# Will this change to a Trainium2 kernel pass its check?

The kernel runs 3 model parts in a row (gemma1b, dsv2, olmo1) on the 8 cores of one Trainium2 chip. It is written with Tile and Bass and kept as a source tree under src/, which a build step joins into one file. The check builds it, runs it in the instruction-level simulator with the race detector on, and compares the outputs with a reference. The source before the change passes.

## The change

~~~diff
--- a/src/olmo1/config.py
+++ b/src/olmo1/config.py
@@ -1,4 +1,4 @@
 BATCH, D, PAIRS = 48, 2048, 96
 SCALE = 0.088388348
-CHUNK = 16
+CHUNK, PLACES = 16, 4
 
--- a/src/olmo1/inputs.py
+++ b/src/olmo1/inputs.py
@@ -1,8 +1,8 @@
 from src.common.stream import tiles
-from src.olmo1.config import CHUNK
+from src.olmo1.config import CHUNK, PLACES
 def load_keys(k, chunk, after):
     h, b = divmod(CHUNK * chunk, 48)
-    k.m["keys", chunk] = k.stream.load(k.sb["o_keys"][:, chunk % 2], k.ins["olmo1_k_past"][b : b + CHUNK, h, :, :].rearrange("b s e -> s b e"), after)
+    k.m["keys", chunk] = k.stream.load(k.sb["o_keys"][:, chunk % PLACES], k.ins["olmo1_k_past"][b : b + CHUNK, h, :, :].rearrange("b s e -> s b e"), after)
 def load_projection(k, i, k0, k1, after):
     out, name = k.sb["o_w"][:, k0:k1, 256 * i : 256 * i + 256], "qkv"[i]
     k.m.setdefault(("o_w", i), []).append(k.stream.load(out, tiles(k.ins[f"olmo1_w_{name}"], k0, k1), after))
--- a/src/olmo1/keys.py
+++ b/src/olmo1/keys.py
@@ -1,10 +1,10 @@
 from src.common.ops import act_copy, copy, turn
-from src.olmo1.config import CHUNK
+from src.olmo1.config import CHUNK, PLACES
 def turn_half(k, chunk, part, bank, on_act):
     sb = k.sb
     k.pe.wait(k.m["keys", chunk], k.banks.free[bank])
     for i in range(8):
-        t = turn(k, k.banks.turn(bank, 128, 128, 128 * i), sb["o_keys"][:, chunk % 2, 8 * part + i, :], k.c["ident"], mark=i == 7)
+        t = turn(k, k.banks.turn(bank, 128, 128, 128 * i), sb["o_keys"][:, chunk % PLACES, 8 * part + i, :], k.c["ident"], mark=i == 7)
     k.m["keys read", chunk] = t
     pair = CHUNK * chunk + 8 * part
     out, src = sb["o_kT"][:, pair : pair + 8, :].rearrange("p a s -> p (a s)"), k.banks.turn(bank, 128, 1024)
--- a/src/olmo1/plan.py
+++ b/src/olmo1/plan.py
@@ -3,7 +3,7 @@
     row = k.sb.row
     row("B", 0, ("o_kT", [128, 96, 128], BF), ("o_w", [128, 16, 768], BF))
     row("B", 24576 + 8192, ("y2_all", [48, 8, 256], BF))
-    row("C", 0, ("o_keys", [128, 2, 16, 128], BF))
+    row("C", 0, ("o_keys", [128, 4, 16, 128], BF))
     at = row("C", 0, ("o_v0", [128, 64, 128], BF), ("y1T", [128, 8, 2, 48], BF), ("o_c", [128, 16, 48], BF), ("o_sq", [128, 16, 48], BF),
              ("o_mix", [128, 8, 2, 48], BF))
     assert at <= 22656
--- a/src/schedule.py
+++ b/src/schedule.py
@@ -91,9 +91,7 @@
     d_inputs.load_tiles(k, "w_lift", 0, 4)
     d_inputs.load_tiles(k, "w_o", 0, 16)
     d_inputs.pad(k, done)
-    for name, tiles in (("gate", (0, 4, 8, 12)), ("up", (0, 4))):
-        for k0 in tiles:
-            d_inputs.load_up(k, name, k0, k0 + 4, done)
+    d_inputs.load_up(k, "gate", 0, 4, done)
 UP = ((0, 2), (1, 3))
 def gemma1b_down(k, g, banks=(0, 1, 2)):
     for c in range(3):
@@ -113,13 +111,12 @@
     act_tables.use(k, "exp")
     gemma1b_down(k, 1, (7, 4, 5))
     fold.fold_lift(k)
-    late(0), late(1)
+    late(0), late(1), late(2)
     finish.start(k, 0, 7)
-    late(2)
+    late(3)
     finish.end(k, 0, 4)
-    late(3)
+    late(4)
     finish.send(k, 0, 5)
-    late(4)
     finish.start(k, 1, 6)
     late(5)
     finish.end(k, 1, 7)
@@ -144,8 +141,12 @@
 def turn_keys(k, banks, *halves):
     for n in halves:
         o_keys.turn_half(k, n // 2, n % 2, banks[n % 2], n % 2 == 1)
-        if n % 2 and n // 2 < 4:
-            o_inputs.load_keys(k, n // 2 + 2, k.m["keys read", n // 2])
+def stream_for_mlp(k):
+    for name, first in (("gate", 4), ("up", 0)):
+        for k0 in range(first, 16, 4):
+            d_inputs.load_up(k, name, k0, k0 + 4, k.m["yr", 0])
+    d_inputs.load_down(k, k.m["folded"])
+    k.m["kT free"] = k.m["up done", 2]
 def dsv2_attention(k):
     project.latents(k, 0, 4)
     project.rotate_keys(k, 0, 3)
@@ -156,15 +157,13 @@
     project.rotate_keys(k, 1, 3)
     queries(k, 1, (5, 6, 7))
     finish.rows(k, 1, (0, 1))
-    for k0 in (8, 12):
-        d_inputs.load_up(k, "up", k0, k0 + 4, k.m["kvT", 1])
-    d_inputs.load_down(k, k.m["folded"])
-    k.m["kT free"] = k.m["up done", 2]
     lift_half(k, 0, (4, 5, 2, 3))
     d_attend.scores(k, 0, 0, 6)
     d_attend.scores(k, 0, 1, 7)
     d_attend.softmax(k, 0, (6, 7))
     lift_half(k, 1, (4, 5, 0, 1))
+    for chunk, free in ((0, k.m["query", 1, 1]), (1, k.m["query", 1, 1]), (2, [k.m["kn", 1, 1], k.m["d_v", 1]])):
+        o_inputs.load_keys(k, chunk, free)
     d_attend.turn_probs(k, 0, 0, 2)
     d_attend.turn_probs(k, 0, 1, 3)
     d_attend.mix(k, 0, 0, 6)
@@ -172,6 +171,7 @@
     d_attend.scores(k, 1, 0, 4)
     d_attend.scores(k, 1, 1, 5)
     d_attend.softmax(k, 1, (4, 5))
+    turn_keys(k, (0, 1), 0)
     finish.start(k, 2, 0)
     finish.end(k, 2, 1)
     d_attend.turn_probs(k, 1, 0, 2)
@@ -179,27 +179,26 @@
     d_attend.mix(k, 1, 0, 6)
     d_attend.mix(k, 1, 1, 7)
     finish.rows(k, 2, (0, 1))
-    for c in (0, 1):
-        o_inputs.load_keys(k, c, [k.m["query", 1, 1], k.m["down", 2]])
-    warm(k, 6, 2)
+    turn_keys(k, (2, 3), 1, 2, 3)
     d_out.w_o(k, 0, 4)
     d_out.residual(k, 0, 4)
-    turn_keys(k, (6, 7), 0)
+    turn_keys(k, (6, 7), 4)
     d_out.send(k, 0, 0)
     d_out.w_o(k, 1, 5)
+    for chunk in (3, 4, 5):
+        o_inputs.load_keys(k, chunk, k.m["d_out", 1] if chunk == 3 else k.m["keys read", chunk - 4])
     d_out.residual(k, 1, 5)
-    turn_keys(k, (6, 7), 1)
+    turn_keys(k, (6, 7), 5)
     d_out.send(k, 1, 1)
-    turn_keys(k, (6, 7), 2, 3)
+    turn_keys(k, (6, 7), 6, 7)
     o_project.prepare(k)
     d_mlp.zero_rows(k)
 def stream_for_olmo1(k):
     for i in range(3):
         for k0 in (0, 8):
-            o_inputs.load_projection(k, i, k0, k0 + 8, k.m["xg", 0] if i + k0 == 0 else ())
-    free = [k.m["d_out", 1], k.m["xg", 1]]
+            o_inputs.load_projection(k, i, k0, k0 + 8, ())
     for part in (2, 3, 4):
-        o_inputs.load_values(k, part, free)
+        o_inputs.load_values(k, part, k.m["keys read", part] if part < 4 else ())
 def dsv2_mlp_and_olmo1(k):
     up = lambda g, j: d_mlp.up_tile(k, g, j, UP[j % 2])
     def down(g, *quads, banks=(0, 1, 2, 3)):
@@ -212,14 +211,16 @@
     d_mlp.act(k, 0)
     up(1, 0)
     down(0, 0, 1, 2, 3, banks=(4, 5, 6, 7))
-    turn_keys(k, (4, 5), 4, 5)
+    turn_keys(k, (4, 5), 8, 9)
     up(1, 1)
-    turn_keys(k, (4, 5), 6, 7)
+    turn_keys(k, (4, 5), 10, 11)
     up(1, 2)
     d_mlp.finish(k, 0, 6)
     o_project.send(k)
     up(1, 3)
-    turn_keys(k, (4, 5), 8, 9)
+    for part in (0, 1):
+        o_inputs.load_values(k, part, k.m["keys read", part + 4])
+    o_inputs.load_wo(k, k.m["y1b", 0])
     up(1, 4)
     up(1, 5)
     d_mlp.act(k, 1)
@@ -232,14 +233,9 @@
         o_project.project(k, i, 5)
     o_project.token_scales(k, 4)
     down(1, 2, 3)
-    turn_keys(k, (6, 7), 10)
+    o_inputs.load_values(k, 5, k.m["d_y", 1].read)
     o_project.rotate(k, 4, 5)
-    turn_keys(k, (6, 7), 11)
     up(2, 1)
-    for part in (0, 1):
-        o_inputs.load_values(k, part, k.m["keys read", 5])
-    o_inputs.load_wo(k, k.m["y1b", 0])
-    o_inputs.load_values(k, 5, k.m["d_y", 1].read)
     o_attend.scores(k, 0, 96, 4)
     up(2, 2)
     o_attend.turn_scores(k, 4, 5, 6)
@@ -266,6 +262,7 @@
     gemma1b_out(k)
     stream_for_dsv2(k)
     gemma1b_mlp(k)
+    stream_for_mlp(k)
     dsv2_attention(k)
     stream_for_olmo1(k)
     dsv2_mlp_and_olmo1(k)
~~~

## Review

Nothing has been printed yet beyond the diff, whose largest part reorders src/schedule.py. This look, taken from the hunks at lines 91 to 171 there, asks in which order the unchanged source issues the loads, the late steps and finish, and which marks each load waits on.

~~~text
$ cat -n src/schedule.py | sed -n '60,139p'
60	    qkv.turn_rotated(k, "k", 2, 0)
61	    qkv.rotate(k, "q", 1, 0)
62	    qkv.turn_rotated(k, "q", 0, 1)
63	    qkv.values(k, 1)
64	    qkv.project(k, "v", 2)
65	    inputs.load_up(k, "w_up", 6, 9, k.pe.last)
66	    attend.scores(k, 0, 2)
67	    qkv.turn_rotated(k, "q", 1, 0)
68	    attend.scores(k, 1, 3)
69	    attend.softmax(k, (2, 3))
70	    qkv.values(k, 2)
71	    turn_x.own_x(k, 6)
72	    inputs.load_down(k, 0, 2, k.pe.last)
73	    attend.turn_probs(k, 0, 4)
74	    attend.turn_probs(k, 1, 5)
75	    attend.mix(k, 7)
76	def gemma1b_out(k):
77	    consts.turn_gains(k, 6)
78	    fold.turn_tables(k, 7)
79	    warm(k, 8, 5)
80	    d_inputs.load_kv(k, [k.m["mix"], k.m["kr", "q", 1], k.m["xo"]])
81	    d_inputs.load_tiles(k, "w_q", 0, 4)
82	    out.w_o(k, 0)
83	    for g in range(3):
84	        out.residual(k, g, (1, 6, 7)[g], 0)
85	    act_tables.use(k, "gelu")
86	def stream_for_dsv2(k):
87	    done = [k.m["x1", 2], k.m["y_attn"]]
88	    d_inputs.load_tiles(k, "w_q", 4, 10, k.m["hT", 0])
89	    inputs.load_down(k, 2, 7)
90	    d_inputs.load_tiles(k, "w_q", 10, 16)
91	    d_inputs.load_tiles(k, "w_lift", 0, 4)
92	    d_inputs.load_tiles(k, "w_o", 0, 16)
93	    d_inputs.pad(k, done)
94	    for name, tiles in (("gate", (0, 4, 8, 12)), ("up", (0, 4))):
95	        for k0 in tiles:
96	            d_inputs.load_up(k, name, k0, k0 + 4, done)
97	UP = ((0, 2), (1, 3))
98	def gemma1b_down(k, g, banks=(0, 1, 2)):
99	    for c in range(3):
100	        mlp.down_part(k, g, c, banks[c], c == 1)
101	def gemma1b_mlp(k):
102	    up = lambda g, j: mlp.up_tile(k, g, j, UP[j % 2])
103	    late = lambda j: mlp.late_tile(k, 2, j, UP[j % 2])
104	    for j in range(7):
105	        up(0, j)
106	        for i in {1: (0, 1), 2: (2, 3), 3: (4, 5), 4: (6, 7), 5: (8,)}.get(j, ()):
107	            fold.fold_tile(k, "wkv", i)
108	    for j in range(7):
109	        up(1, j)
110	        if j > 1:
111	            fold.fold_tile(k, "wq", 2 * j - 4), fold.fold_tile(k, "wq", min(2 * j - 3, 8))
112	    gemma1b_down(k, 0, (4, 5, 6))
113	    act_tables.use(k, "exp")
114	    gemma1b_down(k, 1, (7, 4, 5))
115	    fold.fold_lift(k)
116	    late(0), late(1)
117	    finish.start(k, 0, 7)
118	    late(2)
119	    finish.end(k, 0, 4)
120	    late(3)
121	    finish.send(k, 0, 5)
122	    late(4)
123	    finish.start(k, 1, 6)
124	    late(5)
125	    finish.end(k, 1, 7)
126	    late(6)
127	    finish.send(k, 1, 4)
128	    act_tables.use(k, "gelu")
129	    mlp.late_act(k, 2)
130	    act_tables.use(k, "exp")
131	def queries(k, g, banks):
132	    for part, bank in zip((2, 0, 1), banks):
133	        project.query_tile(k, g, part, bank)
134	    project.rotate_queries(k, g, banks[0])
135	def lift_half(k, g, banks):
136	    a, b, c, d = banks
137	    lift.latent_squares(k, g)
138	    lift.keys(k, g, 0, a)
139	    lift.keys(k, g, 1, b)
~~~

The diff enlarges o_keys in row C of src/olmo1/plan.py from two to four places. This look, taken from the row calls in that hunk, asks which tensors the olmo1 and gemma1b plans place in rows by name and offset.

~~~text
$ grep -rnE 'row\(|def row|assert at|^ {8,}.*\], (BF|F32|FP)' src
src/olmo1/plan.py:4:    row("B", 0, ("o_kT", [128, 96, 128], BF), ("o_w", [128, 16, 768], BF))
src/olmo1/plan.py:5:    row("B", 24576 + 8192, ("y2_all", [48, 8, 256], BF))
src/olmo1/plan.py:6:    row("C", 0, ("o_keys", [128, 2, 16, 128], BF))
src/olmo1/plan.py:7:    at = row("C", 0, ("o_v0", [128, 64, 128], BF), ("y1T", [128, 8, 2, 48], BF), ("o_c", [128, 16, 48], BF), ("o_sq", [128, 16, 48], BF),
src/olmo1/plan.py:8:             ("o_mix", [128, 8, 2, 48], BF))
src/olmo1/plan.py:9:    assert at <= 22656
src/olmo1/plan.py:10:    row("D", 36864, ("o_v1", [128, 16, 128], BF))
src/olmo1/plan.py:11:    at = row("D", 46272, ("o_v2", [128, 16, 128], BF), ("o_wo", [128, 16, 256], BF))
src/olmo1/plan.py:12:    assert at == 58560
src/olmo1/plan.py:13:    at = row("D", 40960, ("o_e", [96, 128], F32), ("o_p", [96, 128], BF), ("o_pT", [128, 96], BF), ("o_qk", [128, 4, 48], BF),
src/olmo1/plan.py:14:             ("o_vT", [128, 96], F32), ("o_q", [128, 96], BF), ("o_qxk", [128, 96], F32))
src/olmo1/plan.py:15:    assert at <= 43712
src/olmo1/plan.py:16:    row("D", 25600, ("o_cg", [128, 16, 48], BF))
src/olmo1/plan.py:17:    row("D", 31232, ("o_s", [128, 96], F32))
src/olmo1/out.py:12:def rows(k, bank):
src/main.py:30:    nc.sync.dma_start(out=outs[1][0:128, :], in_=row("y1_all0"))
src/main.py:31:    nc.sync.dma_start(out=outs[2][:, :], in_=row("y2_all"))
src/main.py:32:    nc.sync.dma_start(out=outs[1][128:256, :], in_=row("y1_all1"))
src/gemma1b/turn_x.py:21:        sb.tiny("x_ssq", [128, 3], F32)
src/gemma1b/plan.py:6:    row("A", 0, ("x_tok", [128, 3, 1152], BF), ("xT", [128, 9, 384], BF), ("w_k", [128, 9, 256], BF), ("w_v", [128, 9, 256], BF),
src/gemma1b/plan.py:7:        ("w_q", [128, 9, 256], BF), ("w_o", [128, 8, 1152], BF))
src/gemma1b/plan.py:8:    row("B", 0, ("w_gate", [128, KT * FF + PAD], BF), ("w_up", [128, KT * FF + PAD], BF), ("w_down", [128, 7, 1152], BF))
src/gemma1b/plan.py:9:    row("C", 22656, ("junk", [128, 3, 1152], BF), ("x48", [48, 1152], BF))
src/gemma1b/plan.py:10:    at = row("D", 0, ("mask", [128, 2, 384], BF), ("cos", [128, 3, 128], BF), ("sin", [128, 3, 128], BF), ("head_gains", [1, 512], BF),
src/gemma1b/plan.py:11:             ("ck", [128, 3, 256], F32), ("sk", [128, 3, 256], F32), ("cq", [128, 2, 256], F32), ("sq", [128, 2, 256], F32),
src/gemma1b/plan.py:12:             ("kT", [128, 2, 384], BF), ("qT", [128, 2, 192], BF), ("v", [128, 3, 256], BF), ("t1", [128, 2, 256], F32),
src/gemma1b/plan.py:13:             ("t2", [128, 2, 256], F32), ("kr", [128, 2, 256], BF), ("prob", [128, 2, 384], F32), ("probn", [128, 2, 384], BF),
src/gemma1b/plan.py:14:             ("probT", [128, 3, 192], BF))
src/gemma1b/plan.py:15:    at = row("D", at, ("mix_src", [128, 8, 2, 24], BF), ("mix", [128, 8, 2, 24], BF), ("cos_q", [128, 2, 128], BF), ("sin_q", [128, 2, 128], BF))
src/gemma1b/plan.py:16:    assert at <= 32768
src/gemma1b/plan.py:17:    at = row("D", 32768, ("xo", [128, KT, OWN], BF), ("x1", [128, KT, OWN], F32))
src/gemma1b/plan.py:19:        at = row("D", at, (f"nsq{slot}", [128, KT, EACH], BF), (f"yg{slot}", [128, KT, EACH], F32), (f"x1g{slot}", [128, KT, EACH], F32))
src/gemma1b/plan.py:21:        at = row("D", at, (f"h_src{g}", [128, KT, EACH], BF), (f"yr_src{g}", [128, KT + 2, EACH], BF))
src/gemma1b/plan.py:22:    at = row("D", at, ("y0_tok", [16, 1152], BF))
src/gemma1b/plan.py:23:    assert at <= 43712
src/gemma1b/plan.py:25:        row("D", BLOCK * g, (f"hT{g}", [128, 8, KT, EACH], BF), (f"hid{g}", [128, 7, 128], BF), (f"y_src{g}", [128, 8, KT, EACH], BF),
src/gemma1b/plan.py:26:            (f"y_dst{g}", [128, 8, KT, EACH], BF))
src/gemma1b/plan.py:27:    row("D", BLOCK * 2 + 2304 + 1792, ("gate2", [128, 7, 128], BF))
src/gemma1b/plan.py:28:    row("D", BLOCK * GROUPS, ("act1", [128, 2, 128], BF))
src/gemma1b/finish.py:27:def rows(k, g, banks):
(73 lines in all)
~~~

The printed rows put o_keys and o_v0 both at byte 0 of C, o_v1 at 36864 and o_v2 at 46272 of D, while a gemma1b row of D is asserted to end by 43712; the row calls of dsv2 were not shown, and lines 60 to 139 gave the load order and marks down to line 130. This look asks in which file dsv2 may place its tensors.

~~~text
$ wc -l src/*
    1 src/NAME
  206 src/build.py
    3 src/common/act_tables.py
   37 src/common/arena.py
   10 src/common/banks.py
   71 src/common/consts.py
   28 src/common/exchange.py
   17 src/common/finished.py
   34 src/common/kit.py
   29 src/common/lanes.py
   23 src/common/norms.py
   28 src/common/ops.py
   23 src/common/softmax.py
   16 src/common/stream.py
    7 src/common/warm.py
   32 src/dsv2/attend.py
    9 src/dsv2/config.py
   42 src/dsv2/fold.py
   31 src/dsv2/inputs.py
   37 src/dsv2/lift.py
   56 src/dsv2/mlp.py
   47 src/dsv2/out.py
   29 src/dsv2/plan.py
   53 src/dsv2/project.py
    9 src/dsv2/rows.py
   39 src/gemma1b/attend.py
    9 src/gemma1b/config.py
   38 src/gemma1b/finish.py
   48 src/gemma1b/inputs.py
   61 src/gemma1b/mlp.py
   43 src/gemma1b/out.py
   28 src/gemma1b/plan.py
   57 src/gemma1b/qkv.py
   18 src/gemma1b/tables.py
   45 src/gemma1b/turn_x.py
   32 src/main.py
   57 src/olmo1/attend.py
    3 src/olmo1/config.py
   14 src/olmo1/inputs.py
   14 src/olmo1/keys.py
   19 src/olmo1/out.py
   17 src/olmo1/plan.py
   46 src/olmo1/project.py
  275 src/schedule.py
 1741 total
~~~

The diff drops the wait on d_out and xg from the values loads and passes an empty wait for part 4. This look, from the load_values calls of the diff, asks which tile each part of load_values fills and which mark the loads leave behind.

~~~text
$ cat -n src/olmo1/inputs.py | sed -n '1,40p'
1	from src.common.stream import tiles
2	from src.olmo1.config import CHUNK
3	def load_keys(k, chunk, after):
4	    h, b = divmod(CHUNK * chunk, 48)
5	    k.m["keys", chunk] = k.stream.load(k.sb["o_keys"][:, chunk % 2], k.ins["olmo1_k_past"][b : b + CHUNK, h, :, :].rearrange("b s e -> s b e"), after)
6	def load_projection(k, i, k0, k1, after):
7	    out, name = k.sb["o_w"][:, k0:k1, 256 * i : 256 * i + 256], "qkv"[i]
8	    k.m.setdefault(("o_w", i), []).append(k.stream.load(out, tiles(k.ins[f"olmo1_w_{name}"], k0, k1), after))
9	def load_values(k, part, after):
10	    h, b = divmod(CHUNK * part, 48)
11	    out = k.sb["o_v0"][:, CHUNK * part : CHUNK * part + CHUNK, :] if part < 4 else k.sb[f"o_v{part - 3}"][:]
12	    k.m.setdefault("o_v", []).append(k.stream.load(out, k.ins["olmo1_v_past"][b : b + CHUNK, h, :, :].rearrange("b s e -> s b e"), after))
13	def load_wo(k, after):
14	    k.m["o_wo"] = k.stream.load(k.sb["o_wo"][:], tiles(k.ins["olmo1_w_o"], 0, 16), after)
~~~

Lines 60 to 139 of src/schedule.py stopped before the rest of the hunks. This look, from those hunks at lines 144 to 266, asks in which order finish.rows, the attention, the olmo1 loads and the start of the MLP stand.

~~~text
$ cat -n src/schedule.py | sed -n '140,219p'
140	    lift.latent_scales(k, g, c)
141	    lift.values(k, g, d)
142	    lift.scale_keys(k, g, 0, a)
143	    lift.scale_keys(k, g, 1, b)
144	def turn_keys(k, banks, *halves):
145	    for n in halves:
146	        o_keys.turn_half(k, n // 2, n % 2, banks[n % 2], n % 2 == 1)
147	        if n % 2 and n // 2 < 4:
148	            o_inputs.load_keys(k, n // 2 + 2, k.m["keys read", n // 2])
149	def dsv2_attention(k):
150	    project.latents(k, 0, 4)
151	    project.rotate_keys(k, 0, 3)
152	    queries(k, 0, (5, 6, 7))
153	    gemma1b_down(k, 2)
154	    finish.rows(k, 0, (3, 4))
155	    project.latents(k, 1, 4)
156	    project.rotate_keys(k, 1, 3)
157	    queries(k, 1, (5, 6, 7))
158	    finish.rows(k, 1, (0, 1))
159	    for k0 in (8, 12):
160	        d_inputs.load_up(k, "up", k0, k0 + 4, k.m["kvT", 1])
161	    d_inputs.load_down(k, k.m["folded"])
162	    k.m["kT free"] = k.m["up done", 2]
163	    lift_half(k, 0, (4, 5, 2, 3))
164	    d_attend.scores(k, 0, 0, 6)
165	    d_attend.scores(k, 0, 1, 7)
166	    d_attend.softmax(k, 0, (6, 7))
167	    lift_half(k, 1, (4, 5, 0, 1))
168	    d_attend.turn_probs(k, 0, 0, 2)
169	    d_attend.turn_probs(k, 0, 1, 3)
170	    d_attend.mix(k, 0, 0, 6)
171	    d_attend.mix(k, 0, 1, 7)
172	    d_attend.scores(k, 1, 0, 4)
173	    d_attend.scores(k, 1, 1, 5)
174	    d_attend.softmax(k, 1, (4, 5))
175	    finish.start(k, 2, 0)
176	    finish.end(k, 2, 1)
177	    d_attend.turn_probs(k, 1, 0, 2)
178	    d_attend.turn_probs(k, 1, 1, 3)
179	    d_attend.mix(k, 1, 0, 6)
180	    d_attend.mix(k, 1, 1, 7)
181	    finish.rows(k, 2, (0, 1))
182	    for c in (0, 1):
183	        o_inputs.load_keys(k, c, [k.m["query", 1, 1], k.m["down", 2]])
184	    warm(k, 6, 2)
185	    d_out.w_o(k, 0, 4)
186	    d_out.residual(k, 0, 4)
187	    turn_keys(k, (6, 7), 0)
188	    d_out.send(k, 0, 0)
189	    d_out.w_o(k, 1, 5)
190	    d_out.residual(k, 1, 5)
191	    turn_keys(k, (6, 7), 1)
192	    d_out.send(k, 1, 1)
193	    turn_keys(k, (6, 7), 2, 3)
194	    o_project.prepare(k)
195	    d_mlp.zero_rows(k)
196	def stream_for_olmo1(k):
197	    for i in range(3):
198	        for k0 in (0, 8):
199	            o_inputs.load_projection(k, i, k0, k0 + 8, k.m["xg", 0] if i + k0 == 0 else ())
200	    free = [k.m["d_out", 1], k.m["xg", 1]]
201	    for part in (2, 3, 4):
202	        o_inputs.load_values(k, part, free)
203	def dsv2_mlp_and_olmo1(k):
204	    up = lambda g, j: d_mlp.up_tile(k, g, j, UP[j % 2])
205	    def down(g, *quads, banks=(0, 1, 2, 3)):
206	        for n in quads:
207	            d_mlp.down(k, g, n // 2, n % 2, banks[n], n % 2 == 1)
208	    d_out.token_scales(k, 0, 5)
209	    act_tables.use(k, "silu")
210	    for j in range(6):
211	        up(0, j)
212	    d_mlp.act(k, 0)
213	    up(1, 0)
214	    down(0, 0, 1, 2, 3, banks=(4, 5, 6, 7))
215	    turn_keys(k, (4, 5), 4, 5)
216	    up(1, 1)
217	    turn_keys(k, (4, 5), 6, 7)
218	    up(1, 2)
219	    d_mlp.finish(k, 0, 6)
~~~

Inputs lines 9 to 12 put part 4 in o_v1, D 36864, and part 5 in o_v2. Hazards: o_v1 loses d_out and xg; early o_keys loads may hit tenants of C, and moved gate or up loads the tenants of their own bytes; banks 0, 2 and 3 take key turns; queue waits may block. From the finish calls, this look asks which gemma1b tensors in D finish reads and which marks follow.

~~~text
$ cat -n src/gemma1b/finish.py | sed -n '1,38p'
1	from src.common.kit import ALU, F32, I32
2	from src.common.norms import squares, token_scale
3	from src.common.ops import act_copy, tt, turn
4	from src.gemma1b.config import EACH, KT
5	from src.gemma1b.mlp import total
6	from src.gemma1b.out import norm_end, norm_start, own
7	def start(k, g, bank):
8	    y, ready = total(k, g, bank)
9	    k.banks.free[bank] = norm_start(k, g, y, ready, k.g["g_m2"])
10	def y0_of(k, g):
11	    return k.sb[f"yr_src{g}"][:, 0:9, :]
12	def end(k, g, bank):
13	    sb, y = k.sb, y0_of(k, g)
14	    a = norm_end(k, g, bank)
15	    k.dve.wait(a)
16	    k.m["y0b", g] = k.m["norm free", g % 2] = tt(k.dve, y, sb[f"yg{g % 2}"][:], sb["x1"][:, :, own(g)], ALU.add)
17	    if g < 2:
18	        k.m["y0 sq", g] = squares(k, y, k.m["y0b", g], sb[f"nsq{g % 2}"][:])
19	def send(k, g, bank):
20	    sb, src = k.sb, k.sb[f"yr_src{g}"]
21	    ones = [sb["twos"][:] if kt < 7 else sb["ones"][:] for kt in range(KT)]
22	    ready = [k.m["y0 sq", g], k.m["twos"]]
23	    scale = src.bitcast(F32)[:].rearrange("p a b -> p (a b)")[:, 72:88]
24	    a = k.m["norm free", g % 2] = token_scale(k, sb[f"nsq{g % 2}"][:], ready, scale, 2048, bank, ones)
25	    k.m["yr", g] = k.exchange.gather(sb[f"yr{g}"].bitcast(I32)[:].rearrange("p r a b -> p r (a b)"), src.bitcast(I32)[:].rearrange("p a b -> p (a b)"),
26	                                      "R p f -> S p R f", after=[a, k.m["y0b", g]])
27	def rows(k, g, banks):
28	    sb, done, before = k.sb, [], k.m.get("y0 read")
29	    k.pe.wait(k.m["y0b", g])
30	    for b, k0, k1 in ((banks[0], 0, 5), (banks[1], 5, 9)):
31	        k.pe.wait(k.banks.free[b])
32	        for kt in range(k0, k1):
33	            t = turn(k, k.banks.turn(b, EACH, 128, 128 * (kt - k0)), y0_of(k, g)[:, kt, :], k.c["ident"], mark=kt == k1 - 1)
34	        k.act.wait(t, before)
35	        e = k.banks.free[b] = act_copy(k, sb["y0_tok"][:, 128 * k0 : 128 * k1], k.banks.turn(b, EACH, 128 * (k1 - k0)))
36	        done.append(e)
37	    k.m["y0_rows", g] = k.exchange.gather(k.out_rows[g][:, :, :], sb["y0_tok"][:], "R p f -> S R p f", after=done)
38	    k.m["y0 read"] = k.m["y0_rows", g].read
~~~

The listing shows src/dsv2/plan.py with 29 lines, and its row calls did not appear in the first grep, so the dsv2 tenants of C, B and D are still unknown. This look asks which dsv2 tensors lie in C from 0 to 16384, and which lie in D near o_v1.

~~~text
$ cat -n src/dsv2/plan.py | sed -n '1,29p'
1	from src.common.kit import BF, F32
2	from src.dsv2.config import FF, GROUPS, PAD
3	def place(k):
4	    row = k.sb.row
5	    row("C", 0, ("d_wq", [128, 9, 384], BF), ("d_wkv", [128, 9, 192], BF), ("d_lift", [128, 4, 512], BF), ("d_wo", [128, 16, 256], BF),
6	        ("d_down", [128, 6, 2048], BF))
7	    row("C", 27264, ("d_wq_raw", [128, 16, 384], BF), ("d_wkv_raw", [128, 16, 192], BF))
8	    row("A", 0, ("d_gate", [128, 16 * FF + PAD], BF), ("d_up", [128, 16 * FF + PAD], BF))
9	    at = row("D", 43712, *((f"yr{h}", [128, 8, 11, 16], BF) for h in (0, 1)),
10	             *((f"kvT{h}", [128, 512], BF) for h in (0, 1)), *((f"kv_src{h}", [128, 64], BF) for h in (0, 1)),
11	             *((f"k_raw{h}", [128, 128], BF) for h in (0, 1)))
12	    at = row("D", at, ("qn", [128, 2, 256], BF), ("q_raw", [128, 256], BF), ("q_rot", [128, 256], BF), ("d_t1", [128, 128], F32),
13	        ("d_t2", [128, 128], F32), ("d_cosT", [128, 256], BF), ("d_sinT", [128, 256], BF), ("d_mix_src", [128, 2, 128], BF),
14	        ("k_rot", [128, 256], BF), ("kn", [128, 2, 256], BF), ("fold", [128, 384], F32))
15	    assert k.sb.at["fold"] == 58304 and at <= 60096
16	    row("D", 60096, ("x2", [128, 2, 256], F32))
17	    row("D", 0, ("lat_sq0", [128, 4, 128], BF), ("lat_r0", [128, 128], F32), ("d_prob0", [128, 2, 128], F32), ("d_probn0", [128, 2, 128], BF),
18	        ("d_probT0", [128, 2, 128], BF), ("d_v", [128, 2, 256], BF), ("d_mix0", [128, 8, 2, 128], BF))
19	    row("D", 8704, ("lat_sq1", [128, 4, 128], BF), ("lat_r1", [128, 128], F32), ("d_probn1", [128, 2, 256], BF), ("d_probT1", [128, 2, 256], BF))
20	    row("D", 13312, ("d_mix1", [128, 8, 2, 128], BF))
21	    row("D", 17408, ("xg1", [128, 8, 258], BF), ("d_prob1", [128, 2, 256], F32))
22	    row("D", 27136, ("xg0", [128, 8, 258], BF), ("xg_src", [128, 2, 258], BF))
23	    row("D", 12288, ("x2_sq", [128, 2, 256], BF))
24	    row("D", 0, ("r2", [128, 256], F32), ("d_a", [128, 6, 128], BF))
25	    row("D", 3584, ("y1_tok", [128, 2, 256], BF), *((f"d_hid{g}", [128, 6, n], BF) for g, (_, n) in enumerate(GROUPS)), ("y1b", [128, 2, 256], BF))
26	    row("D", 8704, *((f"d_y_src{g}", [128, 8, 2, n], BF) for g, (_, n) in enumerate(GROUPS)))
27	    for g, place_ in enumerate((58560, 43712, 32768)):
28	        row("D", place_, (f"d_y_dst{g}", [128, 8, 2, GROUPS[g][1]], BF))
29	    row("B", 24576, ("y1_all0", [128, 8, 256], BF), ("y1_all1", [128, 8, 256], BF))
~~~

finish.py lines 27 to 38: PE turns, ACT copies into y0_tok, then exchange.gather reads it; line 38 keeps that gather's read mark as y0 read. dsv2 plan puts d_wq, d_wkv, d_lift and d_wo under o_keys in C. From the gather call, this look asks which queue issues it, what it waits on and what its read mark and arrival mean.

~~~text
$ cat -n src/common/exchange.py | sed -n '1,28p'
1	from concourse import mybir
2	from src.common.lanes import Mark
3	F32 = mybir.dt.float32
4	class Exchange:
5	    def __init__(self, k):
6	        self.k, self.sends = k, 0
7	        self.all_read = []
8	    def _send(self, after, out, in_, **word):
9	        pool = self.k.pool
10	        pool.wait(after)
11	        n, self.sends = self.sends, self.sends + 1
12	        arrived, read = self.k.tc.alloc_semaphore(f"arrived{n}"), self.k.tc.alloc_semaphore(f"read{n}")
13	        trigger = pool.eng.remote_dma_broadcast_einops(out, in_, remote_sem=arrived, local_sem=read, **word)
14	        mark = Mark(arrived, trigger.ins.remote_sem_inc())
15	        mark.read = Mark(read, pool.eng.remote_dma_broadcast_local_sem_inc)
16	        mark.ready = after
17	        self.all_read.append(mark.read)
18	        return mark
19	    def prime(self):
20	        sb = self.k.sb
21	        if "prime_src" not in sb.tensors:
22	            self.k.m["prime_src"] = self.k.pool.done(self.k.nc.gpsimd.memset(sb.tiny("prime_src", [128, 2], F32)[:], 0.0))
23	        landing = sb.tiny(f"prime{self.sends}", [128, 8, 2], F32)
24	        self.all_read.append(self.gather(landing[:], sb["prime_src"][:], "R p c -> S p R c", after=[self.k.m["prime_src"]]))
25	    def gather(self, out, in_, word, after=()):
26	        return self._send(after, out, in_, repeat=word)
27	    def scatter(self, out, in_, word, after=()):
28	        return self._send(after, out, in_, rearrange=word)
~~~

The finish lines leave open whether d_out 1 or the key turns follow the y0_tok gather, and the listing shows src/dsv2/out.py. This look, from the d_out marks in the diff, asks where d_out 1 and xg are set, on which engine, and whether w_o, residual or send waits on y0 rows.

~~~text
$ cat -n src/dsv2/out.py | sed -n '1,47p'
1	import concourse.bass as bass
2	from src.common.kit import ALU, F32, I32, X
3	from src.common.norms import over_tokens, squares
4	from src.common.ops import copy, mm, rsqrt, tt
5	from src.dsv2.config import YT
6	def _cols(g):
7	    return slice(128 * g, 128 * g + 128)
8	def w_o(k, g, bank):
9	    sb = k.sb
10	    k.pe.wait(k.m["d_mix", g], k.m["loaded", "d_wo"], k.banks.free[bank])
11	    for m in (0, 1):
12	        for j in range(16):
13	            k.m["d_out", g] = mm(k, k.banks.acc(bank, 128, 128, 128 * m), sb["d_wo"][:, j, 128 * m : 128 * m + 128],
14	                                 sb[f"d_mix{g}"][:, j // 2, j % 2, :], j == 0, j == 15, mark=j == 15)
15	def residual(k, g, bank):
16	    sb, dve = k.sb, k.dve
17	    shape = lambda a: a.rearrange("p (r o t) -> p r o t", r=8, o=1)
18	    dve.wait(k.m["d_out", g], k.m["gains"])
19	    for m in (0, 1):
20	        x = sb[f"yr{g}"][:, :, bass.ds((k.dve_pid * 2 + m) % YT, 1), :]
21	        a = tt(dve, shape(sb["x2"][:, m, _cols(g)]), shape(k.banks.acc(bank, 128, 128, 128 * m)), x, ALU.add)
22	    k.banks.free[bank] = k.m["x2", g] = a
23	    dve.wait(a)
24	    e = tt(dve, sb["xg_src"][:, g, 0:256].rearrange("p (m t) -> p m t", m=2), sb["x2"][:, :, _cols(g)], over_tokens(k.g["d_m"], 128), ALU.mult)
25	    k.m["xg_src", g] = e
26	    k.m["x2_sq", g] = squares(k, sb["x2"][:, :, _cols(g)], a, sb["x2_sq"][:, :, _cols(g)])
27	def send(k, g, bank):
28	    sb = k.sb
29	    k.pe.wait(k.m["x2_sq", g], k.m["ones"], k.banks.free[bank])
30	    for m in (0, 1):
31	        t = mm(k, k.banks.acc(bank, 128, 1), sb["x2_sq"][:, m, _cols(g)], sb["ones"][:, 0:1], m == 0, m == 1, mark=m == 1)
32	    k.dve.wait(t)
33	    a = k.banks.free[bank] = copy(k.dve, sb["xg_src"].bitcast(F32)[:, g, 128:129], k.banks.acc(bank, 128, 1))
34	    before = [k.m["y0b", 2], k.m["y0_rows", 2].read] if g else []
35	    k.m["xg", g] = k.exchange.gather(sb[f"xg{g}"].bitcast(I32)[:], sb["xg_src"].bitcast(I32)[:, g, :], "R p c -> S p R c", after=[a, k.m["xg_src", g], *before])
36	def token_scales(k, g, bank):
37	    sb = k.sb
38	    total, scale = sb.tiny(f"x2_total{g}", [128, 1], F32), sb.tiny(f"x2_scale{g}", [128, 1], F32)
39	    k.dve.wait(k.m["xg", g])
40	    parts = sb[f"xg{g}"].bitcast(F32)[:, :, 128:129].rearrange("p r c -> p c r")
41	    a = k.dve.done(k.nc.vector.tensor_reduce(out=total[:], in_=parts, axis=X, op=ALU.add))
42	    k.act.wait(a, k.m["eps"])
43	    a = rsqrt(k, scale[:], scale[:], total[:], 1.0 / 2048, sb["eps"][:])
44	    k.pe.wait(a, k.m["ident_f"], k.banks.free[bank])
45	    t = mm(k, k.banks.acc(bank, 128, 128), scale[:].to_broadcast([128, 128]), sb["ident_f"][:], True, True, mark=True)
46	    k.dve.wait(t)
47	    k.m["r2", g] = k.banks.free[bank] = copy(k.dve, sb["r2"][:, _cols(g)], k.banks.acc(bank, 128, 128))
~~~

The loads of the diff go through k.stream.load, whose ordering and counts were not shown, and marks kn, d_v, query, up done and folded were only seen as names; finish.py lines 28 to 38 showed y0 read. This look asks where y0 read and up done are set and fetched, and in which files the stream and its lanes stand.

~~~text
$ grep -rnE '"y0 read"|"y0_rows"|"kn"|"d_v"|"query"|"up done"|"folded"|"kT free"|"keys read"|"yr", |class (Stream|Lane)|def load\(|Stream\(|Lanes\(|free\[bank\]\)' src
src/olmo1/project.py:40:    k.pe.wait(a, k.m["o_rot"], k.banks.free[bank])
src/olmo1/attend.py:14:    k.pe.wait(a, k.m["ident_f"], k.banks.free[bank])
src/olmo1/attend.py:39:    k.pe.wait(k.m["o_p"], k.banks.free[bank])
src/olmo1/out.py:5:    k.pe.wait(k.m["o_mix"], k.m["o_wo"], k.banks.free[bank])
src/olmo1/out.py:14:    k.pe.wait(k.m["y2b"], k.banks.free[bank])
src/olmo1/keys.py:5:    k.pe.wait(k.m["keys", chunk], k.banks.free[bank])
src/olmo1/keys.py:8:    k.m["keys read", chunk] = t
src/olmo1/keys.py:12:    lane.wait(t, k.m["kT free"])
src/gemma1b/tables.py:4:    k.pe.wait(k.m["g_n"], k.m["ones"], k.banks.free[bank])
src/gemma1b/mlp.py:7:        pe.wait(k.m["hT", g], k.m[w], k.m["pad"], k.banks.free[bank])
src/gemma1b/mlp.py:20:        k.pe.wait(k.m["hT", g], k.banks.free[bank])
src/gemma1b/mlp.py:26:    k.m["up done", g] = t
src/gemma1b/mlp.py:42:    pe.wait(k.m["w_down"], k.banks.free[bank])
src/gemma1b/mlp.py:58:    k.pe.wait(k.m["y", g], k.banks.free[bank])
src/gemma1b/turn_x.py:41:    k.pe.wait(k.m["x48"], k.m["consts"], k.banks.free[bank])
src/gemma1b/finish.py:25:    k.m["yr", g] = k.exchange.gather(sb[f"yr{g}"].bitcast(I32)[:].rearrange("p r a b -> p r (a b)"), src.bitcast(I32)[:].rearrange("p a b -> p (a b)"),
src/gemma1b/finish.py:28:    sb, done, before = k.sb, [], k.m.get("y0 read")
src/gemma1b/finish.py:37:    k.m["y0_rows", g] = k.exchange.gather(k.out_rows[g][:, :, :], sb["y0_tok"][:], "R p f -> S R p f", after=done)
src/gemma1b/finish.py:38:    k.m["y0 read"] = k.m["y0_rows", g].read
src/gemma1b/attend.py:7:    k.pe.wait(k.m["kT"], k.m["qT"][a], k.m["own"], k.banks.free[bank])
src/gemma1b/attend.py:19:    k.pe.wait(k.m["prob", a], k.banks.free[bank])
src/gemma1b/attend.py:28:    k.pe.wait(k.m["probT", 0], k.m["probT", 1], k.m["v"], k.banks.free[bank])
src/gemma1b/qkv.py:50:    k.pe.wait(k.m["kr", what, i], k.banks.free[bank])
src/gemma1b/out.py:8:    k.pe.wait(k.m["w_o"], k.m["mix"], k.banks.free[bank])
src/schedule.py:148:            o_inputs.load_keys(k, n // 2 + 2, k.m["keys read", n // 2])
src/schedule.py:161:    d_inputs.load_down(k, k.m["folded"])
src/schedule.py:162:    k.m["kT free"] = k.m["up done", 2]
src/schedule.py:183:        o_inputs.load_keys(k, c, [k.m["query", 1, 1], k.m["down", 2]])
src/schedule.py:240:        o_inputs.load_values(k, part, k.m["keys read", 5])
src/schedule.py:260:    for name, arrival in (("y0_rows0", k.m["y0_rows", 0]), ("y0_rows1", k.m["y0_rows", 1]), ("y0_rows2", k.m["y0_rows", 2]), ("y1_all0", k.m["y1_rows", 0])):
src/common/warm.py:3:    k.pe.wait(k.m["ones"], k.banks.free[bank])
src/common/kit.py:25:        self.stream = Stream(self)
src/common/stream.py:4:class Stream:
src/common/stream.py:8:    def load(self, out, in_, after=()):
src/common/lanes.py:4:class Lane:
src/common/consts.py:27:    def load(self, out, in_):
src/common/consts.py:62:    k.pe.wait(k.m["consts"], k.m["consts2"], k.banks.free[bank])
src/common/norms.py:10:    k.pe.wait(ready, k.banks.free[bank])
src/dsv2/mlp.py:6:    k.pe.wait(k.m["d_pad"], k.m[w], k.m["xg", h], k.banks.free[bank])
src/dsv2/mlp.py:34:    k.pe.wait(k.m["d_down"], k.m["d_hid", g], k.banks.free[bank])
(70 lines in all)
~~~

d_out 1 is a PE mark of w_o (out.py line 13), whose wait at line 10 does not name y0_rows 2; send lines 34 to 35 put the y0_rows 2 read before the xg 1 gather on pool. The grep gave the fetch and the setting of y0 read (finish.py lines 28 and 38; ACT waits on it at line 34), and kn, d_v and query setters stayed unshown. Which queue runs k.stream.load, in order or not?

~~~text
$ cat -n src/common/stream.py | sed -n '1,16p'
1	from src.common.lanes import Mark
2	def tiles(dram, k0, k1, p=128):
3	    return dram[p * k0 : p * k1, :].rearrange("(k p) c -> p k c", p=p)
4	class Stream:
5	    def __init__(self, k, depth=16):
6	        self.k, self.depth, self.count = k, depth, 0
7	        self.ring = [k.tc.alloc_semaphore(f"stream{i}") for i in range(depth)]
8	    def load(self, out, in_, after=()):
9	        sp = self.k.sp
10	        sp.wait(after)
11	        turn, slot = divmod(self.count, self.depth)
12	        self.count += 1
13	        if turn:
14	            sp.wait(Mark(self.ring[slot], 16 * turn))
15	        sp.eng.dma_start(out=out, in_=in_).then_inc(self.ring[slot], 16)
16	        return Mark(self.ring[slot], 16 * (turn + 1))
~~~

The first grep printed the gemma1b rows of lines 17 to 25 without their loop heads, and neither KT, OWN and EACH nor the d_mix, kn, d_v and query setters have been shown. Which values and loops give y0_tok its offset in D, and where are those marks and every wait on xg and d_mix set?

~~~text
$ grep -rnE '^    for (slot|g|s) in (range|\()|OWN.* = |EACH.* = |KT.* = [0-9]|m\["?(d_mix|xg|kn|d_v|query)|m\[.*(kn|d_v|query|d_mix)"?, ?|m\["xg"|BLOCK =|\.read\b' src
src/main.py:27:    for g in range(3):
src/gemma1b/config.py:2:KT = 9
src/gemma1b/config.py:3:OWN = 48
src/gemma1b/config.py:9:GROUPS, EACH = 3, 16
src/gemma1b/plan.py:3:BLOCK = 8704
src/gemma1b/plan.py:18:    for slot in (0, 1):
src/gemma1b/plan.py:20:    for g in range(GROUPS):
src/gemma1b/plan.py:24:    for g in range(GROUPS):
src/gemma1b/finish.py:38:    k.m["y0 read"] = k.m["y0_rows", g].read
src/schedule.py:83:    for g in range(3):
src/schedule.py:183:        o_inputs.load_keys(k, c, [k.m["query", 1, 1], k.m["down", 2]])
src/schedule.py:199:            o_inputs.load_projection(k, i, k0, k0 + 8, k.m["xg", 0] if i + k0 == 0 else ())
src/schedule.py:200:    free = [k.m["d_out", 1], k.m["xg", 1]]
src/schedule.py:242:    o_inputs.load_values(k, 5, k.m["d_y", 1].read)
src/common/exchange.py:15:        mark.read = Mark(read, pool.eng.remote_dma_broadcast_local_sem_inc)
src/common/exchange.py:17:        self.all_read.append(mark.read)
src/dsv2/mlp.py:6:    k.pe.wait(k.m["d_pad"], k.m[w], k.m["xg", h], k.banks.free[bank])
src/dsv2/mlp.py:12:    for g in range(3):
src/dsv2/mlp.py:35:    for s in range(4):
src/dsv2/project.py:34:    k.m["query", g, part] = k.banks.free[bank] = e
src/dsv2/project.py:49:    k.m["q_rot", g] = _rotate(k, k.sb["q_rot"][:, _cols(g)], k.sb["q_raw"][:, _cols(g)], k.m["query", g, 2], bank, g, k.c["swap64"])
src/dsv2/lift.py:30:    k.m["kn", g, h] = k.banks.free[bank] = tt(k.dve, out, k.banks.acc(bank, 128, 128), k.sb[f"lat_r{g}"][:], ALU.mult)
src/dsv2/lift.py:37:    k.m["d_v", g] = k.banks.free[bank] = activate(k, k.sb["d_v"][:, g, :], k.banks.acc(bank, 128, 256), ACT.Copy, scale=k.sb[f"lat_rows{g}"][:])
src/dsv2/attend.py:6:    k.pe.wait([(k.m["kn", i, h], k.m["k_rot", i]) for i in range(g + 1)], k.m["query", g, h], k.m["q_rot", g], k.banks.free[bank])
src/dsv2/attend.py:13:    k.act.wait(k.m["y", 2].read if g else None)
src/dsv2/attend.py:26:    k.pe.wait(k.m["d_probT", g, h], [k.m["d_v", i] for i in range(g + 1)], k.banks.free[bank])
src/dsv2/attend.py:29:    k.act.wait(t, k.m["d_mix", 0].read if g else None)
src/dsv2/attend.py:32:        k.m["d_mix", g] = k.exchange.gather(sb[f"d_mix{g}"][:], sb["d_mix_src"][:], "R p h t -> S p R h t", after=[e, k.m["y0b", 2] if g else None])
src/dsv2/out.py:10:    k.pe.wait(k.m["d_mix", g], k.m["loaded", "d_wo"], k.banks.free[bank])
src/dsv2/out.py:25:    k.m["xg_src", g] = e
src/dsv2/out.py:34:    before = [k.m["y0b", 2], k.m["y0_rows", 2].read] if g else []
src/dsv2/out.py:35:    k.m["xg", g] = k.exchange.gather(sb[f"xg{g}"].bitcast(I32)[:], sb["xg_src"].bitcast(I32)[:, g, :], "R p c -> S p R c", after=[a, k.m["xg_src", g], *before])
src/dsv2/out.py:39:    k.dve.wait(k.m["xg", g])
~~~

The grep gave KT 9, OWN 48, EACH 16, two slots and three groups; stream.py shows loads in sp order, with ring waits on earlier loads. y0_tok then starts at 40160, inside o_v1's 36864 to 40960. Pool's xg 1 gather carries the y0_rows 2 read at out.py lines 34 to 35, and part 4 loses xg 1. Does the changed kernel race there?

## Verdict

1. Values part 4 (o_v1) waited on d_out 1 and xg 1; now its wait is empty. On sp it follows part 3, which waits on keys read 3, a PE mark.
2. o_v1 takes D 36864 to 40960. gemma1b/plan.py: 32768 + 864 (xo) + 1728 (x1) + 2 x 1440 (slots) + 3 x 640 (h_src, yr_src) = 40160, where y0_tok starts, 2304 bytes long. Bytes 40160 to 40960 are shared.
3. finish.rows(2) fills y0_tok by ACT and pool sends it. The xg 1 gather waits for that send's read mark (dsv2/out.py 34 to 35), so xg 1 guarded o_v1.
4. d_out 1 waits on d_mix 1, gathered before y0_rows 2. Halves 6 and 7 wait on keys 3 and free banks; in rows(2) ACT line 34 waits on the read of y0_rows 1, not of y0_rows 2. xg 1 is awaited by DVE token scales and MLP PE code, likely after half 7. Ring waits cover sp loads alone. Nothing read orders the send's read before the o_v1 write: this weighs most and should fire.
5. C: places 0 and 1 wait on query 1,1, place 2 on kn and d_v, place 3 on d_out 1: likely safe. o_w without xg 0 follows d_out 1 on sp.
6. Open: tenants of A under gate and up, y1b 0 for o_wo, and the bank of finish.start(2); a cycle was not found.

Forecast: data race.

## The check

~~~text
tile_stack_gemma1b_dsv2_olmo1.py: 42 modules, 1575 lines
E   concourse.bass_interp.WorkerRaceCondition: Worker process crashed during simulation: 1 (exit code 1), 2 (exit code 1), 3 (exit code 1), 4 (exit code 1), 5 (exit code 1), 6 (exit code 1), 7 (exit code 1), 8 (exit code 1)
E   Worker 1 raised bass_rust.RaceCondition: Single-core race (core 0)
E   WRITE(timed_kernel/o_v1_225) without proper synchronization with prior op READ(timed_kernel/y0_tok_140) that updates read16 to 16, but this WRITE only waited on read16 >= 0. The prior op reads the source of core 0's remote-DMA group 16: 5 of 8 directions arrived; core 0 semaphore 160: arrival value 4, this WRITE is ordered after 0; core 4 semaphore 160: arrival value 20, this WRITE is ordered after 0; core 5 semaphore 160: arrival value 20, this WRITE is ordered after 0; core 3 semaphore 160: arrival value 20, this WRITE is ordered after 0; core 2 semaphore 160: arrival value 20, this WRITE is ordered after 0 (semaphore values counted in increments since the start of the program). The current op is SDMA packets on HWDGE queue of SP (qSPDynamicHW) engines 0,1,2,3,4,5,6,7,8,9,10,11,12,13,14,15 (#56 on engine 0).
E   Prior Instruction I-2375 :  PL RemoteDMABroadcastHostgenTriggerAnt wait:S[lane_act]>=111 out=[dt.bfloat16@y0_rows2_set:[[1, 1], [1, 147456]]] in=[dt.bfloat16@timed_kernel/y0_tok_140_set:[[1152, 16], [1, 1152]]] contiguous_bytes=2304 remote_sem=160 remote_sem_name=arrived16 local_sem_update=SyncUpdate(sync_type='semaphore', id=161, ant_name='read16', update_mode='sem-add-imm', update_value=16, update_reg=None) src_stride_d=0 src_stride_i=262144 src_stride_j=0 dst_stride_s=36864 dst_stride_i=2304 dst_stride_j=0 dim_i=16 dim_j=1 dst_shared=True cce=0 cce_dtype=0 replica_group_size=8 port_peer_only=False  layer=timed_kernel
E   Current Instruction I-2586 :  SP DMACopy wait:S[stream8]>=48 out=[dt.bfloat16@timed_kernel/o_v1_225_set:[[2048, 128], [128, 16], [1, 128]]] in=[dt.bfloat16@olmo1_v_past_set+540672:[[128, 128], [32768, 16], [1, 128]]] queue=qSPDynamicHW mode=Copy oob_is_err=True cce_op=AluOpType.bypass single_packet=False ant_dge_precooked=True  update:S[stream8]+=16 layer=timed_kernel
E   Prior READ AP: PhysicalAccessPattern(ap=[[1152, 16], [1, 1152]], offset=0, dtype=dt.bfloat16, dynamic_ap_info=None, memref='timed_kernel/y0_tok_140', memsetref='timed_kernel/y0_tok_140_set', shape_register=None, bass_ap=None)
E   Current WRITE AP: PhysicalAccessPattern(ap=[[2048, 128], [128, 16], [1, 128]], offset=0, dtype=dt.bfloat16, dynamic_ap_info=None, memref='timed_kernel/o_v1_225', memsetref='timed_kernel/o_v1_225_set', shape_register=None, bass_ap=None)
E   Shadow view of prior READ:1135
E   Shadow view of current WRITE:1521
E   Prior Instruction Traceback:
E     File "test_sim_stack_gemma1b_dsv2_olmo1.py", line 1161, in test_tile_stack_gemma1b_dsv2_olmo1
E       _rtest()
E     File "test_sim_stack_gemma1b_dsv2_olmo1.py", line 867, in test_tile_stack_gemma1b_dsv2_olmo1
E       _ret = tile_stack_gemma1b_dsv2_olmo1_kernel(tc, ins, outs)
E     File "src/main.py:25, in tile_stack_gemma1b_dsv2_olmo1_kernel
E       schedule__run(k)
E     File "src/schedule.py:266, in schedule__run
E       schedule__dsv2_attention(k)
E     File "src/schedule.py:181, in schedule__dsv2_attention
E       gemma1b_finish__rows(k, 2, (0, 1))
E     File "src/gemma1b/finish.py:37, in gemma1b_finish__rows
E       k.m["y0_rows", g] = k.exchange.gather(k.out_rows[g][:, :, :], sb["y0_tok"][:], "R p f -> S R p f", after=done)
E     File "src/common/exchange.py:26, in gather
E       return self._send(after, out, in_, repeat=word)
E     File "src/common/exchange.py:13, in _send
E       trigger = pool.eng.remote_dma_broadcast_einops(out, in_, remote_sem=arrived, local_sem=read, **word)
E     File "concourse/bass.py", line 830, in remote_dma_broadcast_einops
E   Current Instruction Traceback:
E     File "test_sim_stack_gemma1b_dsv2_olmo1.py", line 1161, in test_tile_stack_gemma1b_dsv2_olmo1
E       _rtest()
E     File "test_sim_stack_gemma1b_dsv2_olmo1.py", line 867, in test_tile_stack_gemma1b_dsv2_olmo1
E       _ret = tile_stack_gemma1b_dsv2_olmo1_kernel(tc, ins, outs)
E     File "src/main.py:25, in tile_stack_gemma1b_dsv2_olmo1_kernel
E       schedule__run(k)
E     File "src/schedule.py:267, in schedule__run
E       schedule__stream_for_olmo1(k)
E     File "src/schedule.py:201, in schedule__stream_for_olmo1
E       olmo1_inputs__load_values(k, part, k.m["keys read", part] if part < 4 else ())
E     File "src/olmo1/inputs.py:12, in olmo1_inputs__load_values
...
E     File "src/common/stream.py:15, in load
E       sp.eng.dma_start(out=out, in_=in_).then_inc(self.ring[slot], 16)
E   caused by RuntimeError: in instruction I-2586: OpDebugInfo(OpDebugInfoData { op_name: None, tensorizer_id: None, filename: Some("tile_stack_gemma1b_dsv2_olmo1.py"), lineno: Some(144), bass_funcname: Some("common_stream__Stream.load"), kernel_name: Some("test_tile_stack_gemma1b_dsv2_olmo1:timed_kernel"), 
E   (The other workers' errors are in this exception's `raised`, and on stderr.)
1 failed
~~~

## Finding the cause

The output answers yes: the o_v1 write from src/schedule.py line 201 met the unfinished y0_tok read of finish.py line 37. What is left to learn is whether the direct read mark, named at finish.py line 38, is enough in place of the old xg 1 wait, and whether the looser loads in A, B and C hold as well.

The message names the SP write of o_v1, ordered only after read16 >= 0, against the pool send of y0_tok, whose source read brings read16 to 16. src/gemma1b/finish.py line 37 issues that send for group 2; y0_tok covers D 40160 to 42464 and o_v1 covers 36864 to 40960, so 800 bytes are shared. Before the change, part 4 waited on xg 1, whose gather waits for the y0_rows 2 read at src/dsv2/out.py lines 34 to 35. The change passes an empty wait for part 4 at src/schedule.py line 201. Sp order behind keys read 3, a PE mark, does not include the end of that read. Waiting on the read mark itself restores the order and leaves parts 2 and 3 early.

~~~diff
--- a/src/schedule.py
+++ b/src/schedule.py
@@ -198,7 +198,7 @@
         for k0 in (0, 8):
             o_inputs.load_projection(k, i, k0, k0 + 8, ())
     for part in (2, 3, 4):
-        o_inputs.load_values(k, part, k.m["keys read", part] if part < 4 else ())
+        o_inputs.load_values(k, part, k.m["keys read", part] if part < 4 else k.m["y0_rows", 2].read)
 def dsv2_mlp_and_olmo1(k):
     up = lambda g, j: d_mlp.up_tile(k, g, j, UP[j % 2])
     def down(g, *quads, banks=(0, 1, 2, 3)):
~~~

The o_v1 race should go away, since sp then waits for read16 to reach 16 before the part 4 load. The check likely passes; the remaining doubt is a second race behind the first, among the tenants of A or the moved o_wo load, which were not read.

~~~text
tile_stack_gemma1b_dsv2_olmo1.py: 42 modules, 1575 lines
Relative error of output 0 in the simulator: 4.993e-03
Relative error of output 1 in the simulator: 6.618e-03
Relative error of output 2 in the simulator: 7.546e-03
1 passed
~~~

## Why

In D, src/olmo1/plan.py places o_v1 at bytes 36864 to 40960, and by src/gemma1b/plan.py y0_tok starts at 40160, so 800 bytes are shared. src/gemma1b/finish.py line 37 has pool send y0_tok. Before the change, part 4 waited on d_out 1 and xg 1, and the xg 1 gather waits for the y0_rows 2 read mark (src/dsv2/out.py lines 34 to 35). The change left part 4 an empty wait, and the first run ended in a RaceCondition: the o_v1 write waited only on read16 >= 0, while the y0_tok read brings read16 to 16. With a wait on that read mark as the one edit, the check passed.

Here the o_v1 load raced when its own wait was empty, and held when that wait, through xg 1 or directly, included the end of the y0_tok read.

Read before the verdict: src/schedule.py:60-139, src/olmo1/inputs.py:1-40, src/schedule.py:140-219, src/gemma1b/finish.py:1-38, src/dsv2/plan.py:1-29, src/common/exchange.py:1-28, src/dsv2/out.py:1-47, src/common/stream.py:1-16.
